# Will this change to a Trainium2 kernel pass its check?

The kernel runs 3 model parts in a row (pe, gru, lumina) on the 8 cores of one Trainium2 chip. It is written with Tile and Bass and kept as a source tree under src/, which a build step joins into one file. The check builds it, runs it in the instruction-level simulator with the race detector on, and compares the outputs with a reference. The source before the change passes.

## The change

~~~diff
--- a/src/common/exchange.py
+++ b/src/common/exchange.py
@@ -7,7 +7,7 @@
 def gather(tc, recv, send, pattern="R p f -> S p R f", hold=False):
     with tc.collective(replica_groups=ALL, shared_outs=[recv], sems=1) as cc:
         n = cc.remote_dma_broadcast_einops(recv, send, remote_sem=cc.sems[0], repeat=pattern)
-        cc.wait_inc(cc.sems[0], n, acquire=[recv], block_collective=hold)
+        return cc.wait_inc(cc.sems[0], n, acquire=[recv], block_collective=hold)
 def publish(tc, sends, whole, stream="outputs"):
     with tc.collective(replica_groups=ALL, shared_outs=[whole], sems=1, stream=stream) as cc:
         n = 0
--- /dev/null
+++ b/src/common/order.py
@@ -0,0 +1,5 @@
+from concourse import mybir
+def behind(tc, later, earlier, reason):
+    info = mybir.DependencyInfo(mybir.DependencyClass.Sync, mybir.DependencyReason.DATA)
+    tc.add_manual_dep(later.ins, earlier.ins.name, info, reason=reason)
+
--- a/src/pe/out.py
+++ b/src/pe/out.py
@@ -8,6 +8,6 @@
 def send_e(tc, t, buf):
     exchange.publish(tc, [(buf[:, :], t["y_e"][:, :], "R (n m) f -> S (R m) (n f)", {"n": 2})], buf[:, :])
 def store(nc, bufs, out):
-    nc.sync.dma_start(out=out[c.FIRST :, :], in_=bufs[0][:, :])
-    nc.sync.dma_start(out=out[0 : c.FIRST, :], in_=bufs[1][:, :])
+    return (nc.sync.dma_start(out=out[c.FIRST :, :], in_=bufs[0][:, :]),
+            nc.sync.dma_start(out=out[0 : c.FIRST, :], in_=bufs[1][:, :]))
 
--- a/src/schedule.py
+++ b/src/schedule.py
@@ -1,4 +1,4 @@
-from src.common import exchange
+from src.common import exchange, order
 from src.common.arena import BF, Arena
 from src.common.consts import Consts
 from src.common.stream import Stream
@@ -42,9 +42,9 @@
     sections.attend(tc, a, t, k, stream, tk)
     exchange.scatter(tc, [(t["lrecv"][:, :, :, :], t["lsend"][:, :, :, :])], "R p n S i -> S p n R i")
     sections.project(tc, a, t, k, stream, tk)
-    exchange.gather(tc, t["lh2_all"][:, :, :, :], t["lh2_own"][:, :, :], "R p q i -> S p R q i")
-    pe_out.store(nc, y0, outs[0])
-    nc.sync.dma_start(out=outs[1][:, :], in_=y1[:, :])
+    arrived = exchange.gather(tc, t["lh2_all"][:, :, :, :], t["lh2_own"][:, :, :], "R p q i -> S p R q i")
+    for store in (*pe_out.store(nc, y0, outs[0]), nc.sync.dma_start(out=outs[1][:, :], in_=y1[:, :])):
+        order.behind(tc, store, arrived, "output stores run beside lumina's MLP, not beside its exchanges")
     sections.feed_forward(tc, a, t, k, stream, tk)
     exchange.scatter(tc, [(t["lpr"][:, u, :], t[f"lps{u}"][:, :]) for u in range(2)], "R (S i) f -> S (R i) f")
     sections.finish(tc, a, t, k)
~~~

## Review

The diff changes src/schedule.py near lines 42-50, where the stores of y0 and y1 now depend on the wait of the lh2_all gather. How are y0 and y1 made, and which sections stand before and after the stores?

~~~text
$ cat -n src/schedule.py | sed -n '1,60p'
1	from src.common import exchange
2	from src.common.arena import BF, Arena
3	from src.common.consts import Consts
4	from src.common.stream import Stream
5	from src.gru import out as gru_out
6	from src.gru import section as gru_section
7	from src.gru.plan import PLAN as GRU_PLAN
8	from src.lumina import mod, sections
9	from src.lumina import out as l_out
10	from src.lumina.plan import EARLY as LUMINA_EARLY
11	from src.lumina.plan import PLAN as LUMINA_PLAN
12	from src.pe import back, front, load, mlp_section
13	from src.pe import out as pe_out
14	from src.pe.plan import PLAN as PE_PLAN
15	def run(tc, ins, outs):
16	    nc = tc.nc
17	    pid = nc.sync.partition_id()
18	    a = Arena(nc)
19	    k = Consts(tc, a)
20	    t = a.place(PE_PLAN)
21	    a.place(LUMINA_EARLY)
22	    a.place(GRU_PLAN)
23	    a.place(LUMINA_PLAN)
24	    nc.vector.memset(t["ones"][:, :], 1.0)
25	    nc.vector.memset(t["V"][:, :, 64:128], 1.0)
26	    k.early(nc)
27	    stream = Stream(tc)
28	    tk = front.section(tc, a, t, k, ins, stream)
29	    tc.no_sync_barrier()
30	    load.own_rows(nc, t, ins, pid)
31	    k.late(nc)
32	    exchange.scatter(tc, [(t["recv_g"][:, :, :], t["send_g"][:, :, :]), (t["recv_e"][:, :, :], t["send_e"][:, :, :])])
33	    back.section(tc, a, t, k, ins, stream, tk)
34	    every = mod.gather(tc, t)
35	    mlp_section.section(tc, a, t, k, ins, stream, tk, every)
36	    y0, y1 = pe_out.buffers(nc), gru_out.buffer(nc)
37	    pe_out.send_g(tc, t, y0[0])
38	    gru_section.section(tc, a, t, k, ins, stream, tk, every)
39	    exchange.gather(tc, t["hn_all"][:, :, :, :], t["hn_own"][:, :, :], "R p q i -> S p R q i", hold=True)
40	    pe_out.send_e(tc, t, y0[1])
41	    gru_out.send(tc, t, y1)
42	    sections.attend(tc, a, t, k, stream, tk)
43	    exchange.scatter(tc, [(t["lrecv"][:, :, :, :], t["lsend"][:, :, :, :])], "R p n S i -> S p n R i")
44	    sections.project(tc, a, t, k, stream, tk)
45	    exchange.gather(tc, t["lh2_all"][:, :, :, :], t["lh2_own"][:, :, :], "R p q i -> S p R q i")
46	    pe_out.store(nc, y0, outs[0])
47	    nc.sync.dma_start(out=outs[1][:, :], in_=y1[:, :])
48	    sections.feed_forward(tc, a, t, k, stream, tk)
49	    exchange.scatter(tc, [(t["lpr"][:, u, :], t[f"lps{u}"][:, :]) for u in range(2)], "R (S i) f -> S (R i) f")
50	    sections.finish(tc, a, t, k)
51	    l_out.send(tc, t)
52	    l_out.store(nc, t, outs[2])
~~~

Lines 36-47 answer for the buffers and stores: y0 and y1 come from pe_out.buffers and gru_out.buffer, are filled by send_g, send_e and gru_out.send, and are stored at 46-47 before feed_forward. The name exchange in the diff leads to its file. How do publish and gather wait, which semaphore do they use, and what acquires the buffers?

~~~text
$ cat -n src/common/exchange.py | sed -n '1,40p'
1	ALL = [list(range(8))]
2	def scatter(tc, pairs, pattern="R p S f -> S p R f"):
3	    with tc.collective(replica_groups=ALL, shared_outs=[r for r, _ in pairs], sems=len(pairs)) as cc:
4	        for (recv, send), sem in zip(pairs, cc.sems):
5	            n = cc.remote_dma_broadcast_einops(recv, send, remote_sem=sem, rearrange=pattern)
6	            cc.wait_inc(sem, n, acquire=[recv])
7	def gather(tc, recv, send, pattern="R p f -> S p R f", hold=False):
8	    with tc.collective(replica_groups=ALL, shared_outs=[recv], sems=1) as cc:
9	        n = cc.remote_dma_broadcast_einops(recv, send, remote_sem=cc.sems[0], repeat=pattern)
10	        cc.wait_inc(cc.sems[0], n, acquire=[recv], block_collective=hold)
11	def publish(tc, sends, whole, stream="outputs"):
12	    with tc.collective(replica_groups=ALL, shared_outs=[whole], sems=1, stream=stream) as cc:
13	        n = 0
14	        for recv, send, pattern, sizes in sends:
15	            n += cc.remote_dma_broadcast_einops(recv, send, remote_sem=cc.sems[0], repeat=pattern, sizes=sizes)
16	        cc.wait_inc(cc.sems[0], n, acquire=[whole])
~~~

The lines show that publish waits with acquire=[whole] on a semaphore of its collective, whose stream is "outputs" by default, while gather names no stream; by the diff, gather now returns the value of wait_inc. Where in the libraries are wait_inc, block_collective and add_manual_dep defined?

~~~text
$ grep -rnE 'def wait_inc|block_collective|add_manual_dep|def add_dep' lib/concourse
(library or docs, not printed)
~~~

The search pointed to lib/concourse/tile.py lines 727-806 for wait_inc, where a wait on a collective's slot without block_collective is described as executing nothing. The gather at src/schedule.py:45 passes no hold, so hold is False. What does wait_inc return then, and does a manual dependency on that wait make a later instruction wait for the semaphore?

~~~text
$ cat -n lib/concourse/tile.py | sed -n '727,806p'
(library or docs, not printed)
~~~

The same search pointed to lib/concourse/tile_rust.pyi line 675 for add_manual_dep, which src/common/order.py in the diff calls with class Sync. What does the method do with a dependency on an instruction that executes nothing, and does it replace or add to the data dependencies of the later instruction?

~~~text
$ cat -n lib/concourse/tile_rust.pyi | sed -n '640,710p'
(library or docs, not printed)
~~~

Lines 736-806 show that wait_inc returns the marker, which executes nothing for the gather since hold is False. The stub at lines 671-674 describes Sync as a wait for the target to finish, with some exceptions, but does not say what a marker that executes nothing gives. Which library lines say how a dependent of a remote_wait_inc marker gets its wait, and whether a manual dependency on one counts?

~~~text
$ grep -rnE 'data_deps_only|def remote_wait_inc|manual_dep.*(marker|remote_wait|wait_inc)|(marker|remote_wait|wait_inc).*manual_dep' lib/concourse
(library or docs, not printed)
~~~

The diff's hunk in src/pe/out.py changes store, and src/schedule.py:36 takes the buffers from pe_out.buffers and gru_out.buffer. Which lines of src/ create these buffers and in which memory, and which DMA instructions stand on nc.sync, whose queue the delayed stores may hold?

~~~text
$ grep -rnE 'nc\.sync|dram_tensor|def buffers?\(|shared_hbm|dma_start|block_collective|stream=|hold=' src
src/pe/front.py:77:        s.vv.wait(nc.sync, 5)
src/pe/front.py:78:        s.ro.wait(nc.sync, 12)
src/pe/mlp_section.py:14:        row = stream.load(nc.sync, t["modrow"][:, :], every.rearrange("r o (c p) -> (r o c) p", p=128))
src/pe/mlp_section.py:15:        s.up.wait(nc.sync, mlp.M // 2)
src/pe/mlp_section.py:17:        s.up.wait(nc.sync, mlp.M)
src/pe/mlp_section.py:19:        s.lw.wait(nc.sync, 1)
src/pe/mlp_section.py:20:        s.bt.wait(nc.sync, 1)
src/pe/back.py:42:        s.md.wait(nc.sync, 1)
src/pe/back.py:44:        s.pj.wait(nc.sync, 3)
src/pe/back.py:46:        s.gm.wait(nc.sync, 1)
src/pe/back.py:47:        s.bb.wait(nc.sync, 2)
src/pe/load.py:8:    sp, pool = nc.sync, nc.gpsimd
src/pe/load.py:25:        nc.sync.dma_start(out=t["xo_g"][16 * s : 16 * s + 16, :], in_=g[s, bass.ds(pid * 16, 16), :])
src/pe/load.py:27:        nc.sync.dma_start(out=t["xo_e"][64 * n : 64 * n + 64, :], in_=ins["pe_x"][bass.ds(pid * 64, 64), 512 * n : 512 * n + 512])
src/pe/load.py:31:        stream.need(nc.sync, ticket)
src/pe/load.py:32:    k["vec"] = [stream.load(nc.sync, t["vrow"][row : row + n, :], ins[name].rearrange("(c p) -> c p", p=128)) for name, row, n in VECS]
src/pe/load.py:33:    k["bc"] = [stream.load(nc.sync, t["bc_g"][:, j, :], ins[name][:].partition_broadcast(128)) for j, name in enumerate(BC)]
src/pe/load.py:37:            stream.need(nc.sync, ticket)
src/pe/load.py:38:        k["bc_e"].append(stream.load(nc.sync, t["bc_e"][64 * n : 64 * n + 64, :, :], t["bc_g"][64 * n : 64 * n + 64, :, 512 * n : 512 * n + 512]))
src/pe/load.py:40:    k["w_o"] = [stream.load(nc.sync, t["w_o"][:, 4 * m : 4 * m + 4, :], w_o[:, 4 * m : 4 * m + 4, :]) for m in range(2)]
src/pe/load.py:42:        k["w_up", half] = [stream.load(nc.sync, t[f"w_up{half}"][:, 2 * m : 2 * m + 2, :], w_up[:, 2 * m : 2 * m + 2, 2048 * half : 2048 * half + 2048]) for m in range(4)]
src/pe/load.py:46:    return [stream.load(nc.sync, t["w_down"][:, 4 * m : 4 * m + 4, :], w[:, 4 * m : 4 * m + 4, :]) for m in range(4 * part, 4 * part + 4)]
src/pe/out.py:4:def buffers(nc):
src/pe/out.py:5:    return nc.dram_tensor("y0_g", [c.ROWS - c.FIRST, c.D], BF), nc.dram_tensor("y0_e", [c.FIRST, c.D], BF)
src/pe/out.py:11:    nc.sync.dma_start(out=out[c.FIRST :, :], in_=bufs[0][:, :])
src/pe/out.py:12:    nc.sync.dma_start(out=out[0 : c.FIRST, :], in_=bufs[1][:, :])
src/gru/section.py:42:        s.dn.wait(nc.sync, 1)
src/gru/section.py:44:        s.dn.wait(nc.sync, 2)
src/gru/load.py:10:    return {"w_in": [stream.load(nc.sync, t["w_in"][:, 3 * m : 3 * m + 3, :], w[:, 3 * m : 3 * m + 3, :]) for m in range(2)]}
src/gru/load.py:12:    sp, k = nc.sync, {}
src/gru/load.py:17:    sp = nc.sync
src/gru/load.py:28:    return [stream.load(nc.sync, t["gxl"][32 * g : 32 * g + 32, :], t["y_g"][64:96, c.OUT_W * (g % 2) : c.OUT_W * (g % 2) + c.OUT_W]) for g in range(4)]
src/gru/out.py:42:def buffer(nc):
src/gru/out.py:43:    return nc.dram_tensor("y1_all", [c.STEPS * 128, c.D], BF)
src/schedule.py:17:    pid = nc.sync.partition_id()
src/schedule.py:39:    exchange.gather(tc, t["hn_all"][:, :, :, :], t["hn_own"][:, :, :], "R p q i -> S p R q i", hold=True)
src/schedule.py:47:    nc.sync.dma_start(out=outs[1][:, :], in_=y1[:, :])
src/common/stream.py:15:        queue.dma_start(out=out, in_=in_).then_inc(sem, 16)
src/common/exchange.py:7:def gather(tc, recv, send, pattern="R p f -> S p R f", hold=False):
src/common/exchange.py:10:        cc.wait_inc(cc.sems[0], n, acquire=[recv], block_collective=hold)
(52 lines in all)
~~~

The src listing, cut at 40 of 52 lines, shows y0 and y1 as DRAM tensors and many waits on nc.sync; no line of src/lumina is among those printed. The library search pointed to lib/concourse/bass.py:848, bass_core_rust.pyi:350 and mybir.pyi:899. What does bass.py say of an instruction made dependent on a marker with data_deps_only?

~~~text
$ cat -n lib/concourse/bass.py | sed -n '846,925p'
(library or docs, not printed)
~~~

The stores stand between sections.project and sections.feed_forward at src/schedule.py:44-48, on the sync queue. The list of sync lines was cut before lumina. Which lines of src/lumina/sections.py put waits, loads or critical sections on nc.sync, and how are the sections project, feed_forward and finish built?

~~~text
$ grep -rnE 'nc\.sync|def |critical|barrier|acquire|stream\.need|with |exchange' src/lumina/sections.py
4:def attend(tc, a, t, k, stream, tk):
9:    with tc.tile_critical(name="lumina_attention", done=done):
47:def project(tc, a, t, k, stream, tk):
52:    with tc.tile_critical(name="lumina_projection", done=done):
65:def feed_forward(tc, a, t, k, stream, tk):
70:    with tc.tile_critical(name="lumina_mlp", done=done):
79:def finish(tc, a, t, k):
84:    with tc.tile_critical(name="lumina_sum", done=done):
~~~

lib/concourse/bass.py:848-853 forwards remote_wait_inc and does not decide the matter. src/lumina/sections.py shows project, feed_forward and finish as tile_critical sections at lines 47-84, without any mention of nc.sync. Which documentation lines say what a manual dependency on a wait marker that executes nothing gives to a later instruction?

~~~text
$ grep -rnE 'manual_dep|remote_wait_inc|executes nothing|data_deps_only|marker' docs
(library or docs, not printed)
~~~

The docs lines treat manual dependencies on sections and tiles, but those lines did not show what one on a marker gives. The earlier search also pointed to lib/concourse/bass_core_rust.pyi:350, the stub of remote_wait_inc. Does that stub say how dependents of a data_deps_only marker wait, and whether a manual dependency on it counts?

~~~text
$ cat -n lib/concourse/bass_core_rust.pyi | sed -n '325,384p'
(library or docs, not printed)
~~~

The list of sync lines showed gru_out.buffer at src/gru/out.py:42, and src/schedule.py:41 sends into y1 through gru_out.send, whose arrival the third store needs. Does that send publish into y1 on the stream "outputs" with the buffer acquired, so that the store keeps its data dependency, and does it share the gather's token?

~~~text
$ cat -n src/gru/out.py | sed -n '25,60p'
25	def residuals(nc, t, s, stream, tk):
26	    pool = nc.gpsimd
27	    for ticket in tk["gb_o"] + tk["gb_ol"] + tk["gxl"]:
28	        stream.need(pool, ticket)
29	    s.kp.wait(pool, s.kp.count())
30	    s.rs.up(pool.tensor_tensor(out=t["gyp"][:, :], in0=t["y_g"][0:64, 0:768], in1=t["gb_o"][:, :], op=ALU.add))
31	    s.rs.wait(pool, 1)
32	    s.rs.up(pool.tensor_tensor(out=t["gxl"][:, :], in0=t["gxl"][:, :], in1=t["gb_ol"][:, :], op=ALU.add))
33	def add_early(nc, a, t, s):
34	    s.rs.wait(nc.vector, 1)
35	    for i, (at, w, bank) in enumerate(HALVES):
36	        s.pe.wait(nc.vector, i + 1)
37	        s.yp.up(nc.vector.tensor_tensor(out=t["gyp"][:, at : at + w], in0=a.bank(bank, w, rows=slice(0, 64)), in1=t["gyp"][:, at : at + w], op=ALU.add))
38	def add_last(nc, a, t, s):
39	    s.pl.wait(nc.vector, 1)
40	    s.rs.wait(nc.vector, 2)
41	    s.yl.up(nc.vector.tensor_tensor(out=t["gyl"][:, :], in0=a.bank(6, c.OUT_W), in1=t["gxl"][:, :], op=ALU.add))
42	def buffer(nc):
43	    return nc.dram_tensor("y1_all", [c.STEPS * 128, c.D], BF)
44	def send(tc, t, buf):
45	    sends = [(buf[0:512, :], t["gyp"][:, :], "R (t i) f -> S (t R i) f", {"t": 4})]
46	    for g in range(2):
47	        sends.append((buf[512:768, c.OUT_W * g : c.OUT_W * g + c.OUT_W], t["gyl"][32 * g : 32 * g + 32, :], "R (t i) f -> S (t R i) f", {"t": 2}))
48	    exchange.publish(tc, sends, buf[:, :])
~~~

src/gru/out.py:44-48 answers yes for the data: send publishes y1 through exchange.publish, acquiring buf on the stream "outputs"; the gather names no stream, so a shared token is unlikely but was not shown. The stub at lines 350-360 gave only a signature, so manual dependencies on a marker stay open. Does the changed kernel build, run without a race and match the reference?

## Verdict

1. The change adds a Sync dependency from the three sync-queue stores to the lh2_all gather's wait.
2. Lost wait: y0 and y1 are DRAM tensors (src/pe/out.py:5, src/gru/out.py:43). y1 goes through publish, which acquires the buffer (src/common/exchange.py:16; src/gru/out.py:48); the diff's context shows the same for send_e. By lib/concourse/tile.py:739-742, this core's later reads of the acquired buffers wait for the arrivals. The diff removes no wait, and add_manual_dep likely only adds one. The body of send_g was not read.
3. Deadlock by cycle: the stores are traced after the gather (src/schedule.py:45-47) and the edge points backward. The gather's send precedes its wait (exchange.py:9-10), so no cycle appears in the lines read. A blocked store on the sync queue should stand behind the work that feeds the send; the bodies of project and feed_forward were not read, so this is likely, not closed.
4. Semaphore reuse: by tile.py:760-761, the ready signal of the next collective with the gather's token, or on its slot, waits the count out; the scatter at line 49 is likely that collective. Whether the added waiter is covered before reuse of a slot was not read; open, likely covered as for other dependents.
5. Marker: hold is False, so it executes nothing (tile.py:745-746). If a manual dependency on it gives no wait, the stores run as before on their data waits. A refusal is open, but no read line states one.
6. Step 4 weighs most; it likely holds, so the kernel passes.

Forecast: passes.

## The check

~~~text
tile_stack_pe_gru_lumina.py: 45 modules, 1977 lines
Relative error of output 0 in the simulator: 3.135e-03
Relative error of output 1 in the simulator: 4.564e-03
Relative error of output 2 in the simulator: 5.016e-03
1 passed
~~~

## What the pass rests on

The check passed with the relative errors of the three outputs between 3.1e-03 and 5.1e-03, so the added dependency left the stores' reads sound, though a pass does not show why. The wait of publish on its buffer, src/common/exchange.py:16, is the candidate guard. Which library lines check that the buffers of a collective are acquired, and so might refuse a wait that names another buffer?

~~~text
$ grep -rnE 'acquire(d|s)?\b.*(shared_outs|must|never|no wait|name)|shared_outs.*acquire|without.*acquire' lib/concourse
(library or docs, not printed)
~~~

The diff's store in src/pe/out.py reads buffers filled by exchange.publish. A change of publish touches each caller. Which lines of src/ call publish, and which of them name t["y_e"], the source that send_e broadcasts?

~~~text
$ grep -rnE 'publish\(|"y_e"' src
src/pe/plan.py:59:    "y_e": ("D", 30720, (128, 512), BF),
src/pe/out.py:7:    exchange.publish(tc, [(buf[:, :], t["y_g"][:, :], "R (t i) f -> S (t R i) f", {"t": 6})], buf[:, :])
src/pe/out.py:9:    exchange.publish(tc, [(buf[:, :], t["y_e"][:, :], "R (n m) f -> S (R m) (n f)", {"n": 2})], buf[:, :])
src/gru/out.py:48:    exchange.publish(tc, sends, buf[:, :])
src/common/exchange.py:11:def publish(tc, sends, whole, stream="outputs"):
src/lumina/out.py:5:    exchange.publish(tc, sends, t["lout"][:, :, :], None)
~~~

The listing shows four callers of publish; src/pe/out.py:9 sends y_e, and src/lumina/out.py:5 passes None as stream, unlike the other three. The library search pointed to lib/concourse/tile.py:629 alone. What does the passage around it say of buffers that no wait acquires, and of what orders a read behind arrivals?

~~~text
$ cat -n lib/concourse/tile.py | sed -n '598,672p'
(library or docs, not printed)
~~~

The candidate patch would leave the wait of publish on its semaphore and acquire the source of its first send instead of the buffer, for the three callers on the stream "outputs". Do any lines of the library refuse an acquire list that is empty or names a buffer outside the collective's shared outputs?

~~~text
$ grep -rnE 'names? (no|a|at least one) buffer|acquire=\[\]|not acquire|data_deps_only|nothing (waits|acquires)|never acquire|unacquired' lib/concourse
(library or docs, not printed)
~~~

The docstring at lib/concourse/tile.py:627-630 answers that data readiness is declared by the acquire and acquire_for_writing of wait_inc and never implied by the token; the last search showed no refusal of another acquired buffer. If publish acquires the source instead of the output buffer, does the new dependency alone still order the stores?

The wait in src/common/exchange.py:16 acquires the whole output buffer, so the stores of y0 and y1 wait for the peers' rows. The new dependency names the wait of the lh2_all gather, which counts another collective's arrivals and says nothing of those rows. If the three waits on the stream "outputs" acquire the source of their first send instead, the store of y1 should keep only the lh2_all wait, and the race detector should report its read against a peer's remote write.

~~~diff
--- a/src/common/exchange.py
+++ b/src/common/exchange.py
@@ -13,5 +13,5 @@
         n = 0
         for recv, send, pattern, sizes in sends:
             n += cc.remote_dma_broadcast_einops(recv, send, remote_sem=cc.sems[0], repeat=pattern, sizes=sizes)
-        cc.wait_inc(cc.sems[0], n, acquire=[whole])
+        cc.wait_inc(cc.sems[0], n, acquire=[whole] if stream is None else [sends[0][1]])
 
~~~

Data race: the build should accept the kernel, and the race detector likely reports a RaceCondition between a store's read of y1_all and a peer's remote write to it.

~~~text
tile_stack_pe_gru_lumina.py: 45 modules, 1977 lines
E   concourse.bass_interp.WorkerRaceCondition: Worker process crashed during simulation: 1 (exit code 1), 2 (exit code 1), 3 (exit code 1), 4 (exit code 1), 5 (exit code 1), 6 (exit code 1), 7 (exit code 1), 8 (exit code 1)
E   Worker 1 raised bass_rust.RaceCondition: Multi-core race on y1_all: prior op issued by core 0, current op issued by core 0 (detected on core 0)
E   READ(y1_all) without proper synchronization with prior op WRITE(y1_all) that updates collective_6_88 to 2, but this READ only waited on collective_6_88 >= 0. The current op is SDMA packets on HWDGE queue of SP (qSPDynamicHW) engines 0,1,2,3,4,5,6,7,8,9,10,11,12,13,14,15 (#123 on engine 0).
E   Prior Instruction I-3527 :  PL RemoteDMABroadcastHostgenTriggerAnt wait:S[monotonic_254]>=R[Pool_monotonic_254_cnt] out=[dt.bfloat16@y1_all_set:[[1, 1], [1, 393216]]] in=[dt.bfloat16@timed_kernel/gyp_209_set:[[768, 64], [1, 768]]] contiguous_bytes=1536 remote_sem=186 remote_sem_name=collective_6_88 local_sem_update=SyncUpdate(sync_type='semaphore', id=198, ant_name='DMAHOSTGEN1_88', update_mode='sem-add-imm', update_value=16, update_reg=None) src_stride_d=0 src_stride_i=4194304 src_stride_j=262144 dst_stride_s=24576 dst_stride_i=196608 dst_stride_j=1536 dim_i=4 dim_j=16 dst_shared=False cce=0 cce_dtype=0 replica_group_size=8 port_peer_only=False  layer=timed_kernel
E   Current Instruction I-3855 :  SP DMACopy wait:S[DMAHOSTGEN0_88]>=64 out=[dt.bfloat16@out_1_set:[[18432, 32], [1, 18432]]] in=[dt.bfloat16@y1_all_set:[[18432, 32], [1, 18432]]] queue=qSPDynamicHW mode=Copy oob_is_err=True cce_op=AluOpType.bypass single_packet=False ant_dge_precooked=False  update:S[DMAHW2_88]+=16 layer=timed_kernel
E   Prior WRITE AP: PhysicalAccessPattern(ap=[[98304, 4], [768, 16], [1, 768]], offset=0, dtype=dt.bfloat16, dynamic_ap_info=None, memref='y1_all', memsetref='y1_all_set', shape_register=None, bass_ap=None)
E   Current READ AP: PhysicalAccessPattern(ap=[[18432, 32], [1, 18432]], offset=0, dtype=dt.bfloat16, dynamic_ap_info=None, memref='y1_all', memsetref='y1_all_set', shape_register=None, bass_ap=None)
E   Shadow view of prior WRITE:2130
E   Shadow view of current READ:2268
E   Prior Instruction Traceback:
E     File "test_sim_stack_pe_gru_lumina.py", line 1161, in test_tile_stack_pe_gru_lumina
E       _rtest()
E     File "test_sim_stack_pe_gru_lumina.py", line 867, in test_tile_stack_pe_gru_lumina
E       _ret = tile_stack_pe_gru_lumina_kernel(tc, ins, outs)
E     File "src/main.py:8, in tile_stack_pe_gru_lumina_kernel
E       schedule__run(tc, ins, outs)
E     File "src/schedule.py:41, in schedule__run
E       gru_out__send(tc, t, y1)
E     File "src/gru/out.py:48, in gru_out__send
E       common_exchange__publish(tc, sends, buf[:, :])
E     File "src/common/exchange.py:15, in common_exchange__publish
E       n += cc.remote_dma_broadcast_einops(recv, send, remote_sem=cc.sems[0], repeat=pattern, sizes=sizes)
E     File "concourse/tile.py", line 989, in remote_dma_broadcast_einops
E     File "concourse/bass.py", line 830, in remote_dma_broadcast_einops
E   Current Instruction Traceback:
E     File "test_sim_stack_pe_gru_lumina.py", line 1161, in test_tile_stack_pe_gru_lumina
E       _rtest()
E     File "test_sim_stack_pe_gru_lumina.py", line 867, in test_tile_stack_pe_gru_lumina
E       _ret = tile_stack_pe_gru_lumina_kernel(tc, ins, outs)
E     File "src/main.py:8, in tile_stack_pe_gru_lumina_kernel
E       schedule__run(tc, ins, outs)
E     File "src/schedule.py:46, in schedule__run
E       for store in (*pe_out__store(nc, y0, outs[0]), nc.sync.dma_start(out=outs[1][:, :], in_=y1[:, :])):
E   caused by RuntimeError: in instruction I-3855: OpDebugInfo(OpDebugInfoData { op_name: None, tensorizer_id: None, filename: Some("tile_stack_pe_gru_lumina.py"), lineno: Some(1962), bass_funcname: Some("schedule__run"), kernel_name: Some("test_tile_stack_pe_gru_lumina:timed_kernel"), 
E   (The other workers' errors are in this exception's `raised`, and on stderr.)
1 failed
~~~

## Why

The change leaves publish's wait (src/common/exchange.py:16) acquiring the buffer it fills and adds an edge from each y0 and y1 store to the earlier-traced lh2_all wait; the check passed. With the edge kept but the three waits on stream "outputs" acquiring their first send's source, worker 1 raised RaceCondition: the sync queue's read of y1_all waited only on collective_6_88 >= 0, while the write sent from src/gru/out.py:48 updates it to 2. The edge did not order that read behind that write. The try forecast a peer's write; in the report core 0 issued both operations. The printed race is on y1_all; neither the y0 stores nor any effect of the edge is isolated.

In these runs, the y1 store held where its publish's wait acquired y1_all, and raced where that wait acquired gyp instead.

Read before the verdict: src/schedule.py:1-60, src/common/exchange.py:1-40, lib/concourse/tile.py:727-806, lib/concourse/tile_rust.pyi:640-710, lib/concourse/bass.py:846-925, lib/concourse/bass_core_rust.pyi:325-384, src/gru/out.py:25-60.
